# Will this change to a Trainium2 kernel pass its check?

The kernel runs 3 model parts in a row (aimv2, helium, llama1b) on the 8 cores of one Trainium2 chip. It is written with Tile and Bass and kept as a source tree under src/, which a build step joins into one file. The check builds it, runs it in the instruction-level simulator with the race detector on, and compares the outputs with a reference. The source before the change passes.

## The change

~~~diff
--- a/src/aimv2/loads.py
+++ b/src/aimv2/loads.py
@@ -1,31 +1,28 @@
-from src.aimv2.config import KT, TILES
+from src.aimv2.config import TILES
+from src.common import gains
 from src.common.types import P, ds
 def load_entry(k, p):
-    ins = k.ins
-    x = ins["aimv2_x"]
-    rows = [(f"x{t}", p.x[t], p.x[t][:], x[t * P : (t + 1) * P, :]) for t in range(TILES)]
-    gains = [
-        ("gains", k.gains.raw, k.gains.raw[0:8, :], ins["aimv2_g_a"][:].rearrange("(k p) -> k p", p=P)),
-        ("gains", k.gains.raw, k.gains.raw[8:16, :], ins["aimv2_g_m"][:].rearrange("(k p) -> k p", p=P)),
-        ("gains", k.gains.raw, k.gains.raw[16:32, :], ins["helium_g_a"][:].rearrange("(k p) -> k p", p=P)),
-        ("gains", k.gains.raw, k.gains.raw[32:48, :], ins["llama1b_g_a"][:].rearrange("(k p) -> k p", p=P)),
-    ]
+    ins, x = k.ins, k.ins["aimv2_x"]
+    rows = [(p.x[t], p.x[t][:], x[t * P : (t + 1) * P, :]) for t in range(TILES)]
+    first = gains.loads(k, k.gains.first, gains.FIRST)
     projections = []
     for part, w in enumerate((p.w1a, p.w1b)):
         for i, name in enumerate(("aimv2_w_q", "aimv2_w_k", "aimv2_w_v")):
             src = ins[name][part * 512 : part * 512 + 512, :].rearrange("(k p) c -> p k c", p=P)
-            projections.append(("w1", w, w[:, :, i, :], src))
-    k.stream.load("load_entry", rows[:1] + gains + rows[1:] + projections)
+            projections.append((w, w[:, :, i, :], src))
+    k.stream.load("load_entry", rows + first, ("sync", "scalar"))
+    k.stream.load("load_qkv", projections)
 def load_rest(k, p):
     ins = k.ins
     own = ins["aimv2_x"][:, ds(k.pid * P, P)].rearrange("(t p) c -> p t c", p=P)
     k.nc.sync.dma_start(p.xs[:], own)
     down = ins["aimv2_w_down"]
     k.stream.load("load_mlp", [
-        ("wo", p.wo, p.wo[:], ins["aimv2_w_o"][:, :].rearrange("(k p) c -> p k c", p=P)),
-        ("wg", p.wg, p.wg[:], ins["aimv2_w_gate"][:, :].rearrange("(k p) c -> p k c", p=P)),
-        ("wu", p.wu, p.wu[:], ins["aimv2_w_up"][:, :].rearrange("(k p) c -> p k c", p=P)),
-        ("wd", p.wd, p.wd[:, 0:2, :], down[0 : 2 * P, :].rearrange("(k p) c -> p k c", p=P)),
-        ("wd", p.wd, p.wd[0:96, 2, :], down[2 * P :, :]),
+        (p.wo, p.wo[:], ins["aimv2_w_o"][:, :].rearrange("(k p) c -> p k c", p=P)),
+        (p.wg, p.wg[:], ins["aimv2_w_gate"][:, :].rearrange("(k p) c -> p k c", p=P)),
+        (p.wu, p.wu[:], ins["aimv2_w_up"][:, :].rearrange("(k p) c -> p k c", p=P)),
+        (p.wd, p.wd[:, 0:2, :], down[0 : 2 * P, :].rearrange("(k p) c -> p k c", p=P)),
+        (p.wd, p.wd[0:96, 2, :], down[2 * P :, :]),
+        *gains.loads(k, k.gains.second, gains.SECOND),
     ])
 
--- a/src/aimv2/mlp_up.py
+++ b/src/aimv2/mlp_up.py
@@ -5,7 +5,7 @@
 GATE, UP, TURN = (4, 6), (5, 7), (0, 1)
 def gains(k, p, lane, w, tiles):
     for i in tiles:
-        g = k.consts.gains[:, GAIN_M + i : GAIN_M + i + 1]
+        g = k.consts.gains1[:, GAIN_M + i : GAIN_M + i + 1]
         if lane is k.act:
             n = lane.add(k.nc.scalar.activation(w[:, i, :], w[:, i, :], ACT.Copy, scale=g))
         else:
--- a/src/aimv2/qkv.py
+++ b/src/aimv2/qkv.py
@@ -6,7 +6,7 @@
     values = v[:].rearrange("p (t c) -> p t c", t=TILES)
     for i in range(KT):
         w = (p.w1a, p.w1b)[i // 4][:, i % 4, :, :]
-        gain = k.consts.gains[:, i : i + 1]
+        gain = k.consts.gains1[:, i : i + 1]
         n = dve.add(nc.vector.tensor_scalar(w, w, gain, None, ALU.mult))
         pe.wait(n)
         one = dict(start=i == 0, stop=i == KT - 1)
--- a/src/common/consts.py
+++ b/src/common/consts.py
@@ -14,7 +14,8 @@
     "zeros": ([P, P], BF16),
     "identf": ([P, P], F32),
     "exponent": ([P, 4], F32),
-    "gains": ([P, 48], F32),
+    "gains1": ([P, 16], F32),
+    "gains2": ([P, 32], F32),
 }
 class Consts:
     def __init__(self, arena_, touched):
--- a/src/common/gains.py
+++ b/src/common/gains.py
@@ -1,14 +1,23 @@
 from src.common.arena import wide
 from src.common.types import BF16, P
-ROWS = 48
+FIRST = (("aimv2_g_a", 8), ("aimv2_g_m", 8))
+SECOND = (("helium_g_a", 16), ("llama1b_g_a", 16))
 class Gains:
     def __init__(self, arena_, at, end):
-        self.raw, self.end = arena_.place("gain_rows", [ROWS, P], BF16, at, end)
-def turn(k, number):
-    nc, raw, bank = k.nc, k.gains.raw, k.bank[number]
-    n = k.pe.add(nc.tensor.transpose(wide(bank)[:, 0:ROWS], raw[:], k.consts.ident[0:ROWS, 0:ROWS]))
+        self.first, at = arena_.place("gain_rows1", [16, P], BF16, at, end)
+        self.second, self.end = arena_.place("gain_rows2", [32, P], BF16, at, end)
+def loads(k, raw, inputs):
+    out, row = [], 0
+    for name, n in inputs:
+        out.append((raw, raw[row : row + n, :], k.ins[name][:].rearrange("(k p) -> k p", p=P)))
+        row += n
+    return out
+def turn(k, number, raw, columns):
+    nc, bank, rows = k.nc, k.bank[number], raw.shape[0]
+    k.take(k.pe, number)
+    n = k.pe.add(nc.tensor.transpose(wide(bank)[:, 0:rows], raw[:], k.consts.ident[0:rows, 0:rows]))
     k.pe.over(raw)
     k.dve.wait(n)
-    k.dve.add(nc.vector.tensor_copy(k.consts.gains[:], wide(bank)[:, 0:ROWS]))
+    k.give(k.dve.add(nc.vector.tensor_copy(columns[:], wide(bank)[:, 0:rows])), number)
     k.dve.over(bank)
 
--- a/src/common/stream.py
+++ b/src/common/stream.py
@@ -3,17 +3,14 @@
     def __init__(self, tc):
         self.tc, self.nc = tc, tc.nc
         self.ring = [tc.alloc_semaphore(f"load{i}") for i in range(RING)]
-        self.count = [0] * RING
-        self.next, self.at = 0, {}
-    def load(self, name, loads):
-        done = {}
+        self.next = 0
+    def load(self, name, loads, queues=("sync",)):
+        done, count = {}, {}
         with self.tc.tile_critical(name=name, done=done):
-            for key, tensor, dst, src in loads:
+            for j, (tensor, dst, src) in enumerate(loads):
                 i = self.next % RING
                 self.next += 1
-                self.count[i] += 16
-                self.nc.sync.dma_start(dst, src).then_inc(self.ring[i], 16)
-                seen = sum(16 for s, _ in done if s is self.ring[i])
-                done.setdefault((self.ring[i], seen + 16), []).append(tensor[:])
-                self.at.setdefault(key, []).append(i)
+                count[i] = count.get(i, 0) + 16
+                getattr(self.nc, queues[j % len(queues)]).dma_start(dst, src).then_inc(self.ring[i], 16)
+                done.setdefault((self.ring[i], count[i]), []).append(tensor[:])
 
--- a/src/helium/config.py
+++ b/src/helium/config.py
@@ -6,7 +6,7 @@
 COLUMNS = 512
 EPS = 1e-06
 SCALE = 0.088388348
-GAIN = 16
+GAIN = 0
 STAT = 1
 def z_tile(a, t):
     return a.zR[t], a.zR[t][:]
--- a/src/helium/loads.py
+++ b/src/helium/loads.py
@@ -6,9 +6,9 @@
     for w, first in ((b.wqkv, 0), (b.wtwin, 1024)):
         for c, n, name in ((0, HEADS * P, "helium_w_q"), (HEADS * P, P, "helium_w_k"), (HEADS * P + P, P, "helium_w_v")):
             src = ins[name][first : first + 1024, :].rearrange("(k p) c -> p k c", p=P)
-            loads.append(("wqkv", w, w[:, :, c : c + n], src))
+            loads.append((w, w[:, :, c : c + n], src))
     for raw, name in ((b.cosn, "helium_cos"), (b.sinn, "helium_sin")):
-        loads.append(("tables", raw, raw[:], ins[name][:, :].rearrange("(t p) c -> p t c", p=P)))
-    loads.append(("wo", b.wo, b.wo[:], ins["helium_w_o"][:, :].rearrange("(k p) c -> p k c", p=P)))
+        loads.append((raw, raw[:], ins[name][:, :].rearrange("(t p) c -> p t c", p=P)))
+    loads.append((b.wo, b.wo[:], ins["helium_w_o"][:, :].rearrange("(k p) c -> p k c", p=P)))
     k.stream.load("load_helium", loads)
 
--- a/src/helium/weights.py
+++ b/src/helium/weights.py
@@ -2,7 +2,7 @@
 from src.helium.config import GAIN
 def add_up(k, b, tiles):
     for i in tiles:
-        low, high = (k.consts.gains[:, GAIN + j : GAIN + j + 1] for j in (i, i + 8))
+        low, high = (k.consts.gains2[:, GAIN + j : GAIN + j + 1] for j in (i, i + 8))
         n = k.act.add(k.nc.scalar.activation(b.wtwin[:, i, :], b.wtwin[:, i, :], ACT.Copy, scale=high))
         k.dve.wait(n)
         b.at["added", i] = k.dve.add(k.nc.vector.scalar_tensor_tensor(
--- a/src/llama1b/config.py
+++ b/src/llama1b/config.py
@@ -8,6 +8,6 @@
 OUT = 256
 EPS = 1e-06
 SCALE = 0.125
-GAIN = 32
+GAIN = 16
 STAT = 2
 
--- a/src/llama1b/enter.py
+++ b/src/llama1b/enter.py
@@ -17,7 +17,7 @@
     k.exchange.gather(c.xR[:], c.xs[:], "R p j c -> S p R j c")
 def gain(k, c):
     x = c.xR[:].rearrange("p r j c -> p (r j) c")
-    columns = k.consts.gains[:, GAIN : GAIN + KT].unsqueeze(2).to_broadcast([P, KT, SEQS])
+    columns = k.consts.gains2[:, GAIN : GAIN + KT].unsqueeze(2).to_broadcast([P, KT, SEQS])
     c.at["gained"] = k.dve.add(k.nc.vector.tensor_tensor(c.xg[:], x, columns, ALU.mult))
     k.dve.over(c.xg)
     c.at["squared"] = k.dve.add(k.nc.vector.tensor_tensor(c.sq[:], x, x, ALU.mult))
--- a/src/llama1b/loads.py
+++ b/src/llama1b/loads.py
@@ -4,17 +4,17 @@
     def source(name):
         return k.ins[name][:, 0, :, :].rearrange("b (p t) e -> p b t e", p=P)
     k.stream.load("load_cache", [
-        ("kc", c.kc, c.kc[:], source("llama1b_k_past")),
-        ("vc", c.vc, c.vc[:], source("llama1b_v_past")),
+        (c.kc, c.kc[:], source("llama1b_k_past")),
+        (c.vc, c.vc[:], source("llama1b_v_past")),
     ])
 def load_weights(k, c):
     ins, loads = k.ins, []
     for first, n, name in ((0, HEADS * HEAD, "q"), (HEADS * HEAD, HEAD, "k"), ((HEADS + 1) * HEAD, HEAD, "v")):
         src = ins[f"llama1b_w_{name}"][:, :].rearrange("(k p) c -> p k c", p=P)
         for w, tiles in ((c.wqkv[0], slice(0, FIRST)), (c.wqkv[1], slice(FIRST, KT))):
-            loads.append(("wqkv", w, w[:, :, first : first + n], src[:, tiles, :]))
+            loads.append((w, w[:, :, first : first + n], src[:, tiles, :]))
     for raw, name in ((c.cosn, "cos"), (c.sinn, "sin")):
-        loads.append(("tables", raw, raw[:], ins[f"llama1b_{name}"][0:1, :].to_broadcast([SEQS, 32])))
-    loads.append(("wo", c.wo, c.wo[:], ins["llama1b_w_o"][:, :].rearrange("(k p) c -> p k c", p=P)))
+        loads.append((raw, raw[:], ins[f"llama1b_{name}"][0:1, :].to_broadcast([SEQS, 32])))
+    loads.append((c.wo, c.wo[:], ins["llama1b_w_o"][:, :].rearrange("(k p) c -> p k c", p=P)))
     k.stream.load("load_llama1b", loads)
 
--- a/src/schedule.py
+++ b/src/schedule.py
@@ -43,8 +43,8 @@
     return [
         (consts.first,),
         (a_loads.load_entry, a),
-        (gains.turn, 7),
         (a_norm.run, a),
+        (gains.turn, 7, k.gains.first, k.consts.gains1),
         (a_loads.load_rest, a),
         (consts.rest,),
         (a_qkv.run, a),
@@ -67,6 +67,7 @@
         (o, a, t3), (o_send, a, t3), (o, a, t0), (o_send, a, t0),
         (a_up.squares, a, t2), (sums, a, t2), (roots, a, t2),
         (u, a, t2, 0), (turn, a, t1), (u, a, t2, 1), (act, a, t2), (down, a, t1), (a_down.send, a, t1),
+        (gains.turn, 1, k.gains.second, k.consts.gains2),
         (h_weights.add_up, b, range(4)),
         (a_up.squares, a, t3), (sums, a, t3), (roots, a, t3),
         (u, a, t3, 0), (turn, a, t2), (u, a, t3, 1), (act, a, t3), (down, a, t2), (a_down.send, a, t2),
~~~

## Review

The change splits the gain tile, moves gains.turn, and spreads load_entry over two queues. In which order does src/schedule.py run its steps, and which steps stand before and after the two gains.turn places?

~~~text
$ cat -n src/schedule.py | sed -n '1,80p'
1	from contextlib import ExitStack
2	from src.aimv2 import attention as a_att
3	from src.aimv2 import fold as a_fold
4	from src.aimv2 import loads as a_loads
5	from src.aimv2 import mlp_down as a_down
6	from src.aimv2 import mlp_up as a_up
7	from src.aimv2 import norm as a_norm
8	from src.aimv2 import plan as a_plan
9	from src.aimv2 import project as a_project
10	from src.aimv2 import qkv as a_qkv
11	from src.common import arena, consts, exchange, gains
12	from src.common.core import Core
13	from src.common.play import play
14	from src.helium import attention as h_att
15	from src.helium import loads as h_loads
16	from src.helium import norm as h_norm
17	from src.helium import plan as h_plan
18	from src.helium import project as h_project
19	from src.helium import qkv as h_qkv
20	from src.helium import weights as h_weights
21	from src.llama1b import cache as l_cache
22	from src.llama1b import enter as l_enter
23	from src.llama1b import loads as l_loads
24	from src.llama1b import mix as l_mix
25	from src.llama1b import plan as l_plan
26	from src.llama1b import project as l_project
27	from src.llama1b import qkv as l_qkv
28	from src.llama1b import scores as l_scores
29	def run(tc, ins, outs):
30	    with ExitStack() as stack:
31	        k = Core(tc, ins, outs, stack)
32	        k.pid = k.nc.sync.partition_id()
33	        a = a_plan.Plan(k.arena)
34	        b = h_plan.Plan(k.arena, a.receive_end)
35	        c = l_plan.Plan(k.arena, b.work_end, b.receive_end)
36	        k.gains = gains.Gains(k.arena, k.consts.end, arena.CONSTS_END)
37	        k.own_slot = (k.nc.vector.partition_id() % 4) * 2
38	        with exchange.opened(tc, a.received + b.received + c.received, 32) as k.exchange, tc.manual_schedule():
39	            play(k, "enter", enter(k, a))
40	            play(k, "aimv2", aimv2(k, a, b, c))
41	            play(k, "helium", helium(k, a, b, c))
42	def enter(k, a):
43	    return [
44	        (consts.first,),
45	        (a_loads.load_entry, a),
46	        (gains.turn, 7),
47	        (a_norm.run, a),
48	        (a_loads.load_rest, a),
49	        (consts.rest,),
50	        (a_qkv.run, a),
51	    ]
52	def aimv2(k, a, b, c):
53	    t1, t2, t3, t0 = 1, 2, 3, 0
54	    s, w, m, m_send = a_att.scores, a_att.weights, a_att.mix, a_att.send
55	    o, o_send = a_project.run, a_project.send
56	    steps = [
57	        (s, a, t1), (s, a, t2), (w, a, t1), (s, a, t3), (w, a, t2), (m, a, t1), (m_send, a, t1),
58	        (s, a, t0), (w, a, t3), (m, a, t2), (m_send, a, t2), (w, a, t0),
59	        (o, a, t1), (o_send, a, t1), (m, a, t3), (m_send, a, t3), (o, a, t2), (o_send, a, t2), (m, a, t0), (m_send, a, t0),
60	        (h_loads.load_all, b),
61	        (a_up.gains, a, k.dve, a.wg, range(8)), (a_up.gains, a, k.dve, a.wu, range(4)), (a_up.gains, a, k.act, a.wu, range(4, 8)),
62	        (a_up.squares, a, t1),
63	    ]
64	    u, sums, roots, act, turn, down = a_up.products, a_up.sums, a_up.roots, a_up.activate, a_up.turn, a_down.run
65	    steps += [
66	        (u, a, t1, 0), (u, a, t1, 1), (sums, a, t1), (roots, a, t1), (act, a, t1),
67	        (o, a, t3), (o_send, a, t3), (o, a, t0), (o_send, a, t0),
68	        (a_up.squares, a, t2), (sums, a, t2), (roots, a, t2),
69	        (u, a, t2, 0), (turn, a, t1), (u, a, t2, 1), (act, a, t2), (down, a, t1), (a_down.send, a, t1),
70	        (h_weights.add_up, b, range(4)),
71	        (a_up.squares, a, t3), (sums, a, t3), (roots, a, t3),
72	        (u, a, t3, 0), (turn, a, t2), (u, a, t3, 1), (act, a, t3), (down, a, t2), (a_down.send, a, t2),
73	        (h_weights.add_up, b, range(4, 8)), (h_weights.angles, b),
74	        (a_fold.run, a, t1), (a_fold.send, a, t1), (a_fold.rows, a, t1), (a_fold.send_rows, a, t1),
75	        (l_loads.load_cache, c), (l_loads.load_weights, c),
76	        (a_up.squares, a, t0), (sums, a, t0), (roots, a, t0),
77	        (turn, a, t3), (down, a, t3), (a_down.send, a, t3),
78	        (a_fold.run, a, t2), (a_fold.send, a, t2), (a_fold.rows, a, t2), (a_fold.send_rows, a, t2),
79	    ]
80	    return steps
~~~

Lines 42 to 79 give the enter order, with gains.turn on bank 7 before a_norm.run, and the aimv2 list, where the changed list puts the second turn on bank 1 after a_down.send of t1. The schedule shows gains.turn placed in a manual schedule with numbered banks. How do take and give work in src/common/core.py?

~~~text
$ cat -n src/common/core.py | sed -n '1,20p'
1	from src.common.arena import Arena
2	from src.common.consts import Consts
3	from src.common.lanes import Lanes
4	from src.common.stream import Stream
5	class Core(Lanes):
6	    def __init__(self, tc, ins, outs, stack):
7	        super().__init__(tc)
8	        self.nc, self.ins, self.outs = tc.nc, ins, outs
9	        self.arena = Arena(tc.nc, stack)
10	        self.bank = self.arena.bank
11	        self.consts = Consts(self.arena, self.touched)
12	        self.stream = Stream(tc)
13	        self.exchange = None
14	        self.held = {}
15	    def take(self, lane, *names):
16	        lane.wait(*(self.held.get(name) for name in names))
17	    def give(self, mark, *names):
18	        for name in names:
19	            self.held[name] = mark
20	        return mark
~~~

src/common/core.py shows take as a wait on the mark held under a name and give as the setting of it. How do wait, add, over and touched in src/common/lanes.py turn these marks into semaphores?

~~~text
$ cat -n src/common/lanes.py | sed -n '1,45p'
1	from contextlib import contextmanager
2	from dataclasses import dataclass
3	@dataclass(frozen=True)
4	class Mark:
5	    lane: "Lane"
6	    section: int
7	    n: int
8	class Lane:
9	    def __init__(self, tc, engine, name):
10	        self.engine, self.sem = engine, tc.alloc_semaphore(name)
11	        self.n, self.section, self.done = 0, 0, None
12	    def begin(self, section, done):
13	        self.n, self.section, self.done = 0, section, done
14	    def add(self, inst):
15	        inst.then_inc(self.sem, 1)
16	        self.n += 1
17	        return Mark(self, self.section, self.n)
18	    def wait(self, *marks):
19	        for m in marks:
20	            if m is not None and m.section == self.section:
21	                self.engine.wait_ge(m.lane.sem, m.n)
22	    def over(self, *tensors):
23	        self.done.setdefault((self.sem, self.n), []).extend(t[:] for t in tensors)
24	class Lanes:
25	    def __init__(self, tc):
26	        nc = tc.nc
27	        self.tc, self.sections = tc, 0
28	        self.touched = {}
29	        self.pe = Lane(tc, nc.tensor, "pe")
30	        self.act = Lane(tc, nc.scalar, "act")
31	        self.dve = Lane(tc, nc.vector, "dve")
32	        self.pool = Lane(tc, nc.gpsimd, "pool")
33	        self.all = (self.pe, self.act, self.dve, self.pool)
34	    @contextmanager
35	    def section(self, name):
36	        self.sections += 1
37	        self.touched.clear()
38	        done = {}
39	        for lane in self.all:
40	            lane.begin(self.sections, done)
41	        with self.tc.tile_critical(name=name, done=done):
42	            yield
43	            for lane in self.all:
44	                if lane.n:
45	                    lane.over(*self.touched.values())
~~~

src/common/lanes.py lines 18 to 21 issue a wait only for a mark of the present section, and over records tensors under a semaphore and count. How does src/common/play.py cut steps into sections, and are stream loads steps inside or outside them?

~~~text
$ cat -n src/common/play.py | sed -n '1,18p'
1	OUTSIDE = ("send", "store", "load")
2	def play(k, name, steps):
3	    inside, count = [], 0
4	    def flush():
5	        nonlocal count
6	        if inside:
7	            with k.section(f"{name}{count}"):
8	                for fn, *args in inside:
9	                    fn(k, *args)
10	            inside.clear()
11	            count += 1
12	    for step in steps:
13	        if step[0].__name__.split("__")[-1].startswith(OUTSIDE):
14	            flush()
15	            step[0](k, *step[1:])
16	        else:
17	            inside.append(step)
18	    flush()
~~~

src/common/play.py puts every step whose name does not begin with send, store or load into one section up to the next such step. Hazards so far: gains2 read in the section that writes it, banks 7 and 1, load counts. Does Consts add any wait?

~~~text
$ cat -n src/common/consts.py | sed -n '1,50p'
1	from src.common import arena
2	from src.common.types import ALU, BF16, F32, P
3	NEG = -(2.0**100)
4	STAT = (2.0**-8, 2.0**-10, 2.0**-11)
5	PLACES = {
6	    "ident": ([P, P], BF16),
7	    "ones": ([P, P], BF16),
8	    "causal": ([P, P], BF16),
9	    "swap": ([P, P], BF16),
10	    "pick": ([P, 16], BF16),
11	    "own_key": ([64, 16], BF16),
12	    "upper": ([64, P], BF16),
13	    "stat": ([P, 4], BF16),
14	    "zeros": ([P, P], BF16),
15	    "identf": ([P, P], F32),
16	    "exponent": ([P, 4], F32),
17	    "gains": ([P, 48], F32),
18	}
19	class Consts:
20	    def __init__(self, arena_, touched):
21	        self.tensors, self.end = arena_.lay(PLACES, arena.CONSTS, arena.CONSTS_END)
22	        self.touched = touched
23	    def __getattr__(self, name):
24	        tensor = self.__dict__["tensors"][name]
25	        self.touched[name] = tensor
26	        return tensor
27	def first(k):
28	    nc, c = k.nc, k.consts
29	    n = k.dve.add(nc.vector.memset(c.ones[:], 1.0))
30	    k.pool.wait(n)
31	    k.pool.add(nc.gpsimd.affine_select(c.ident[:], c.ones[:], [[-1, P]], ALU.is_equal, 0.0, base=0, channel_multiplier=1))
32	    k.pool.add(nc.gpsimd.memset(c.exponent[:], -0.5))
33	def rest(k):
34	    nc, c = k.nc, k.consts
35	    g = nc.gpsimd
36	    k.pool.add(g.memset(c.zeros[:], 0.0))
37	    for i, value in enumerate(STAT):
38	        k.pool.add(g.memset(c.stat[:, i : i + 1], value))
39	    n = k.pool.add(g.tensor_scalar(c.swap[:], c.ones[:], -1.0, None, ALU.mult))
40	    k.pool.wait(n)
41	    k.pool.add(g.affine_select(c.causal[:], c.zeros[:], [[-1, P]], ALU.is_ge, NEG, base=0, channel_multiplier=1))
42	    pairs = c.swap[:].rearrange("p (i s) -> p i s", s=2)
43	    k.pool.add(g.affine_select(pairs[:, :, 0], pairs[:, :, 0], [[-2, 64]], ALU.is_equal, 0.0, base=-1, channel_multiplier=1))
44	    k.pool.add(g.affine_select(pairs[:, :, 1], c.ones[:, 0:64], [[-2, 64]], ALU.is_equal, 0.0, base=0, channel_multiplier=1))
45	    k.pool.add(g.affine_select(c.pick[:], c.ones[:, 0:16], [[-2, 16]], ALU.is_equal, 0.0, base=-1, channel_multiplier=1))
46	    k.pool.add(g.affine_select(c.upper[:], c.ones[0:64, :], [[-1, P]], ALU.is_equal, 0.0, base=64, channel_multiplier=1))
47	    n = k.pool.add(g.affine_select(c.own_key[:], c.zeros[0:64, 0:16], [[-4, 16]], ALU.is_ge, NEG, base=0, channel_multiplier=1))
48	    k.pool.wait(n)
49	    k.pool.add(g.affine_select(c.own_key[:], c.own_key[:], [[4, 16]], ALU.is_ge, NEG, base=3, channel_multiplier=-1))
50	    k.pool.add(g.tensor_copy(c.identf[:], c.ident[:]))
~~~

src/common/consts.py lines 23 to 26 record a tile as touched only when the attribute is fetched, which src/schedule.py would do for gains1 at list time. For the gains2 hazard, which engine reads the gain columns first in src/helium/weights.py, and does that engine wait for anything before it?

~~~text
$ cat -n src/helium/weights.py | sed -n '1,16p'
1	from src.common.types import ACT, ALU
2	from src.helium.config import GAIN
3	def add_up(k, b, tiles):
4	    for i in tiles:
5	        low, high = (k.consts.gains[:, GAIN + j : GAIN + j + 1] for j in (i, i + 8))
6	        n = k.act.add(k.nc.scalar.activation(b.wtwin[:, i, :], b.wtwin[:, i, :], ACT.Copy, scale=high))
7	        k.dve.wait(n)
8	        b.at["added", i] = k.dve.add(k.nc.vector.scalar_tensor_tensor(
9	            b.wqkv[:, i, :], b.wqkv[:, i, :], low, b.wtwin[:, i, :], ALU.mult, ALU.add))
10	    k.dve.over(b.wqkv, b.wtwin)
11	def angles(k, b):
12	    g = k.nc.gpsimd
13	    for wide, raw in ((b.cosf, b.cosn), (b.sinf, b.sinn)):
14	        for s in range(2):
15	            k.pool.add(g.tensor_copy(wide[:, :, :, s], raw[:]))
16	    k.pool.over(b.cosn, b.sinn, b.cosf, b.sinf)
~~~

src/helium/weights.py line 6 puts the activation on k.act with scale high. What do the pages under docs say on tile_critical, its done argument and the waits of a section on earlier sections?

~~~text
$ grep -rnE 'tile_critical|done=' docs
(library or docs, not printed)
~~~

The search pointed to lines 118 to 160 of docs/trainium-docs/programming-models/02-tile.md. What do those doc lines say of waits inside a section, of tiles left out of done, and of semaphore counts shared between sections?

~~~text
$ cat -n docs/trainium-docs/programming-models/02-tile.md | sed -n '116,176p'
(library or docs, not printed)
~~~

By line 118 a body gets no waits from Tile between its own instructions. Under done=, line 153 orders each of them behind what was done before the section on its own operands, and by line 160 a hand-placed tensor missing from done keeps the drains in place. For the bank 1 hazard, which banks do sums and turn in src/aimv2/mlp_up.py take, and do these wait for the mark that the second gains.turn gives?

~~~text
$ cat -n src/aimv2/mlp_up.py | sed -n '1,79p'
1	from src.aimv2.config import EPS, GAIN_M, HID, HIDDEN, KT, STAT, turn_of
2	from src.common import matmul, norms
3	from src.common.arena import wide
4	from src.common.types import ACT, ALU, P
5	GATE, UP, TURN = (4, 6), (5, 7), (0, 1)
6	def gains(k, p, lane, w, tiles):
7	    for i in tiles:
8	        g = k.consts.gains[:, GAIN_M + i : GAIN_M + i + 1]
9	        if lane is k.act:
10	            n = lane.add(k.nc.scalar.activation(w[:, i, :], w[:, i, :], ACT.Copy, scale=g))
11	        else:
12	            n = lane.add(lane.engine.tensor_scalar(w[:, i, :], w[:, i, :], g, None, ALU.mult))
13	        p.at["gained", id(w), i] = n
14	    lane.over(w)
15	def squares(k, p, t):
16	    x = p.x1R[t]
17	    p.at["squared", t] = k.dve.add(k.nc.vector.tensor_tensor(p.sq[t][:], x[:], x[:], ALU.mult))
18	    k.dve.over(x, p.sq[t])
19	def products(k, p, t, part):
20	    nc, i = k.nc, turn_of(t) % 2
21	    gate, up = k.bank[GATE[i]], k.bank[UP[i]]
22	    if part == 0:
23	        k.take(k.pe, GATE[i], UP[i])
24	    for j in range(part * KT // 2, (part + 1) * KT // 2):
25	        one = dict(start=j == 0, stop=j == KT - 1)
26	        k.pe.wait(p.at.get(("gained", id(p.wg), j)), p.at.get(("gained", id(p.wu), j)))
27	        nc.tensor.matmul(gate[:, 0:HIDDEN], p.x1R[t][:, j, :], p.wg[:, j, :], **one)
28	        inst = nc.tensor.matmul(up[:, 0:HIDDEN], p.x1R[t][:, j, :], p.wu[:, j, :], **one)
29	    p.at["multiplied", t] = k.pe.add(inst)
30	    k.pe.over(p.x1R[t], p.wg, p.wu, gate, up)
31	def sums(k, p, t):
32	    number = TURN[turn_of(t) % 2]
33	    bank = k.bank[number]
34	    k.take(k.pe, number)
35	    k.pe.wait(p.at["squared", t])
36	    column = k.consts.stat[:, STAT : STAT + 1]
37	    p.at["summed", t] = k.pe.add(matmul.accumulate(k.nc, bank[:, 0:1], [(p.sq[t][:, j, :], column) for j in range(KT)]))
38	    k.pe.over(p.sq[t], bank)
39	def roots(k, p, t):
40	    nc, number = k.nc, TURN[turn_of(t) % 2]
41	    bank = k.bank[number]
42	    k.dve.wait(p.at["summed", t])
43	    n = k.give(k.dve.add(norms.add_eps(nc.vector, p.mean[t][:], bank[:, 0:1], 4 * EPS)), number)
44	    k.dve.over(bank)
45	    k.pool.wait(n)
46	    n = p.at["rooted", t] = k.pool.add(norms.inverse_root(k, p.rh[t][:], p.mean[t][:]))
47	    k.pool.over(p.mean[t])
48	    k.dve.wait(n)
49	    p.at["halved", t] = k.dve.add(norms.twice_square(nc, p.c[t][:], p.rh[t][:]))
50	    k.dve.over(p.rh[t], p.c[t])
51	def activate(k, p, t):
52	    nc, i = k.nc, turn_of(t) % 2
53	    gate, up = k.bank[GATE[i]], k.bank[UP[i]]
54	    k.take(k.act, ("tanh", i))
55	    k.act.wait(p.at["multiplied", t], p.at["rooted", t])
56	    n = k.act.add(nc.scalar.activation(p.tanh[i][:], gate[:, 0:HIDDEN], ACT.Tanh, scale=p.rh[t][:]))
57	    k.act.over(p.rh[t])
58	    k.take(k.dve, ("gate", i), ("hid", i))
59	    k.dve.wait(n)
60	    n = k.dve.add(nc.vector.scalar_tensor_tensor(p.gate[i][:], p.tanh[i][:], 1.0, gate[:, 0:HIDDEN], ALU.add, ALU.mult))
61	    k.give(n, GATE[i], ("tanh", i))
62	    k.dve.over(gate, p.tanh[i])
63	    k.dve.wait(n, p.at["halved", t])
64	    n = k.dve.add(nc.vector.scalar_tensor_tensor(p.hid[i][:], up[:, 0:HIDDEN], p.c[t][:], p.gate[i][:], ALU.mult, ALU.mult))
65	    p.at["hidden", t] = k.give(n, UP[i], ("gate", i))
66	    k.dve.over(up, p.gate[i], p.c[t], p.hid[i])
67	def turn(k, p, t):
68	    nc, i = k.nc, turn_of(t) % 2
69	    bank = k.bank[TURN[i]]
70	    out = wide(bank)[:, 0 : 3 * P].rearrange("p (j c) -> p j c", j=3)
71	    k.take(k.pe, TURN[i])
72	    k.pe.wait(p.at["hidden", t])
73	    n = k.pe.add(matmul.turn_blocks(nc, out, p.hid[i], k.consts.ident, HID))
74	    k.give(n, ("hid", i))
75	    k.pe.over(p.hid[i])
76	    k.act.wait(n)
77	    k.act.add(nc.scalar.copy(p.hidT[t][:, 0:2, :], out[:, 0:2, :]))
78	    p.at["turned", t] = k.give(k.act.add(nc.scalar.copy(p.hidT[t][0:96, 2, :], out[0:96, 2, :])), TURN[i])
79	    k.act.over(bank, p.hidT[t])
~~~

The mlp_up lines settle bank 1 inside the section. Does src/aimv2/norm.py use bank 7, the bank of the first gains.turn now standing behind it?

~~~text
$ cat -n src/aimv2/norm.py | sed -n '1,28p'
1	from src.aimv2.config import EPS, KT, TILES, WIDTH
2	from src.common import matmul, norms
3	from src.common.arena import wide
4	from src.common.types import P
5	def run(k, p):
6	    nc, act, dve, pool, pe = k.nc, k.act, k.dve, k.pool, k.pe
7	    squared = [act.add(norms.square_rows(nc, p.h[t][:], p.ssq[t][:], p.x[t][:], WIDTH)) for t in range(TILES)]
8	    turned = []
9	    def copy_out(lane, copy, t):
10	        lane.wait(turned[t])
11	        lane.add(copy(p.hT[:, :, t * P : (t + 1) * P], wide(k.bank[t])[:].rearrange("p (k c) -> p k c", k=KT)))
12	        lane.over(k.bank[t], p.hT)
13	    for t in range(TILES):
14	        pool.wait(squared[t])
15	        n = pool.add(norms.add_eps(nc.gpsimd, p.ssq[t][:], p.ssq[t][:], EPS))
16	        pool.wait(n)
17	        n = pool.add(norms.inverse_root(k, p.r[t][:], p.ssq[t][:]))
18	        pool.over(p.ssq[t])
19	        dve.wait(n)
20	        n = dve.add(norms.scale_rows(nc, nc.vector, p.h[t][:], p.x[t][:], p.r[t][:]))
21	        dve.over(p.x[t], p.r[t])
22	        pe.wait(n)
23	        out = wide(k.bank[t])[:].rearrange("p (k c) -> p k c", k=KT)
24	        turned.append(pe.add(matmul.turn_blocks(nc, out, p.h[t], k.consts.ident, matmul.even_blocks(KT))))
25	        pe.over(p.h[t])
26	        if t:
27	            copy_out(dve, nc.vector.tensor_copy, t - 1)
28	    copy_out(act, nc.scalar.copy, TILES - 1)
~~~

src/aimv2/mlp_up.py lines 32 to 34 and 71 show sums and turn taking their bank before use, and src/aimv2/norm.py uses banks 0 to 3 for its tiles. For the bank hazard, which banks does src/aimv2/mlp_down.py use, and does act or vector work stand there?

~~~text
$ cat -n src/aimv2/mlp_down.py | sed -n '1,22p'
1	from src.aimv2.config import HID
2	from src.common import matmul
3	from src.common.types import P
4	BANKS = (2, 3)
5	def run(k, p, t):
6	    nc = k.nc
7	    k.pe.wait(p.at["turned", t])
8	    for g, (lane, copy) in enumerate(((k.act, nc.scalar.copy), (k.dve, nc.vector.tensor_copy))):
9	        bank = k.bank[BANKS[g]]
10	        k.take(k.pe, BANKS[g])
11	        for i in range(4):
12	            c = (4 * g + i) * P
13	            pairs = [(p.wd[0:w, j, c : c + P], p.hidT[t][0:w, j, :]) for j, (_, w) in enumerate(HID)]
14	            inst = matmul.accumulate(nc, bank[:, i * P : (i + 1) * P], pairs)
15	        n = k.pe.add(inst)
16	        lane.wait(n)
17	        n = lane.add(copy(p.dns[t][:, 4 * g : 4 * g + 4, :], bank[:].rearrange("p (i c) -> p i c", i=4)))
18	        k.give(n, BANKS[g])
19	        lane.over(bank, p.dns[t])
20	    k.pe.over(p.wd, p.hidT[t])
21	def send(k, p, t):
22	    k.exchange.scatter(p.dnR[t][:], p.dns[t][:], "R p S c -> S p R c")
~~~

mlp_down uses banks 2 and 3. For gains2, act reads it with no wait on the vector copy. How does the simulator treat bytes that hold no value yet?

~~~text
$ grep -rnE 'uninit_|_uninit|require_finite|nan_init|init_nan|uninitialized|before (it|they) (is|are|was|were) written|unwritten (byte|memory|SBUF|sbuf|element)' lib/concourse
(library or docs, not printed)
~~~

The search pointed to lines 453 to 465 of lib/concourse/bass_interp_rust.pyi, where a default check makes a read of unwritten bytes raise. By line 153 of the Tile page act's read of wtwin also stands behind the load of wtwin; how late that load ends was not shown. Does the changed kernel stop on the gains2 read of act?

## Verdict

1. The change splits the gain rows and columns, puts load_entry on two queues, and turns the second rows right before h_weights.add_up.
2. Before, gains.turn ran in an enter section and add_up in a later aimv2 section, so Tile ordered the write of gains before the read.
3. Now src/common/play.py lines 12 to 18 put the turn and add_up in one section behind a_down.send. The Tile page, line 118, says that Tile puts no waits between the instructions of one body.
4. In src/helium/weights.py line 6 act reads gains2 as scale with no wait on the vector copy; the vector engine waits for act at line 7, not the reverse. The turn makes the vector copy wait for its PE transpose. Nothing orders the copy before act's read.
5. In src/aimv2/mlp_down.py lines 8 to 17 act copies the first half and the vector engine the second, so act likely arrives first and reads gains2 unwritten. The simulator raises on unwritten bytes by default. How late the wtwin load ends stays open.
6. Bank 1: src/aimv2/mlp_up.py lines 34 and 71 take it. Bank 7: src/aimv2/norm.py uses banks by tile number.
7. gains1 is fetched at list time, and src/common/lanes.py line 37 clears touched, so it is left out of done; line 160 of the page then keeps drains. A hang from those drains was not fully closed. Ring counts restart per section, as line 147 allows.

Forecast: bad read.

## The check

~~~text
tile_stack_aimv2_helium_llama1b.py: 42 modules, 1376 lines
E   concourse.bass_interp.WorkerFailure: Worker process crashed during simulation: 1 (exit code 1), 2 (exit code 1), 3 (exit code 1), 4 (exit code 1), 5 (exit code 1), 6 (exit code 1), 7 (exit code 1), 8 (exit code 1)
E   Worker 1 raised RuntimeError: Attempt to read data for sbuf tensor timed_kernel/gains2_106 (id: 19) accessed memory that's uninitialized [len(self.mem_ids) = 237]
E   caused by RuntimeError: in instruction I-995: OpDebugInfo(OpDebugInfoData { op_name: None, tensorizer_id: None, filename: Some("tile_stack_aimv2_helium_llama1b.py"), lineno: Some(926), bass_funcname: Some("helium_weights__add_up"), kernel_name: Some("test_tile_stack_aimv2_helium_llama1b:timed_kernel"), 
E   (The other workers' errors are in this exception's `raised`, and on stderr.)
1 failed
~~~

## Finding the cause

The run stopped on an unwritten read of gains2 in helium_weights__add_up, as forecast. Does check.log name the engine and the instruction, or print a warning on drains kept for a tile left out of done?

~~~text
$ grep -rnE 'engine|Activation|drain|left out|leaves out|warn|WARN|Race|I-995' check.log
1:WARNING: tile_critical section (traced at src/common/lanes.py:41) still waits and drains, because done= leaves out timed_kernel/gains1_105
18:RuntimeError: in instruction I-995: OpDebugInfo(OpDebugInfoData { op_name: None, tensorizer_id: None, filename: Some("tile_stack_aimv2_helium_llama1b.py"), lineno: Some(926), bass_funcname: Some("helium_weights__add_up"), kernel_name: Some("test_tile_stack_aimv2_helium_llama1b:time
36:RuntimeError: in instruction I-995: OpDebugInfo(OpDebugInfoData { op_name: None, tensorizer_id: None, filename: Some("tile_stack_aimv2_helium_llama1b.py"), lineno: Some(926), bass_funcname: Some("helium_weights__add_up"), kernel_name: Some("test_tile_stack_aimv2_helium_llama1b:time
54:RuntimeError: in instruction I-995: OpDebugInfo(OpDebugInfoData { op_name: None, tensorizer_id: None, filename: Some("tile_stack_aimv2_helium_llama1b.py"), lineno: Some(926), bass_funcname: Some("helium_weights__add_up"), kernel_name: Some("test_tile_stack_aimv2_helium_llama1b:time
72:RuntimeError: in instruction I-995: OpDebugInfo(OpDebugInfoData { op_name: None, tensorizer_id: None, filename: Some("tile_stack_aimv2_helium_llama1b.py"), lineno: Some(926), bass_funcname: Some("helium_weights__add_up"), kernel_name: Some("test_tile_stack_aimv2_helium_llama1b:time
90:RuntimeError: in instruction I-995: OpDebugInfo(OpDebugInfoData { op_name: None, tensorizer_id: None, filename: Some("tile_stack_aimv2_helium_llama1b.py"), lineno: Some(926), bass_funcname: Some("helium_weights__add_up"), kernel_name: Some("test_tile_stack_aimv2_helium_llama1b:time
108:RuntimeError: in instruction I-995: OpDebugInfo(OpDebugInfoData { op_name: None, tensorizer_id: None, filename: Some("tile_stack_aimv2_helium_llama1b.py"), lineno: Some(926), bass_funcname: Some("helium_weights__add_up"), kernel_name: Some("test_tile_stack_aimv2_helium_llama1b:tim
126:RuntimeError: in instruction I-995: OpDebugInfo(OpDebugInfoData { op_name: None, tensorizer_id: None, filename: Some("tile_stack_aimv2_helium_llama1b.py"), lineno: Some(926), bass_funcname: Some("helium_weights__add_up"), kernel_name: Some("test_tile_stack_aimv2_helium_llama1b:tim
144:RuntimeError: in instruction I-995: OpDebugInfo(OpDebugInfoData { op_name: None, tensorizer_id: None, filename: Some("tile_stack_aimv2_helium_llama1b.py"), lineno: Some(926), bass_funcname: Some("helium_weights__add_up"), kernel_name: Some("test_tile_stack_aimv2_helium_llama1b:tim
[cut]
~~~

Which lines of src/common/gains.py as it now stands write columns, and what mark do they leave for act?

~~~text
$ cat -n src/common/gains.py | sed -n '1,23p'
1	from src.common.arena import wide
2	from src.common.types import BF16, P
3	FIRST = (("aimv2_g_a", 8), ("aimv2_g_m", 8))
4	SECOND = (("helium_g_a", 16), ("llama1b_g_a", 16))
5	class Gains:
6	    def __init__(self, arena_, at, end):
7	        self.first, at = arena_.place("gain_rows1", [16, P], BF16, at, end)
8	        self.second, self.end = arena_.place("gain_rows2", [32, P], BF16, at, end)
9	def loads(k, raw, inputs):
10	    out, row = [], 0
11	    for name, n in inputs:
12	        out.append((raw, raw[row : row + n, :], k.ins[name][:].rearrange("(k p) -> k p", p=P)))
13	        row += n
14	    return out
15	def turn(k, number, raw, columns):
16	    nc, bank, rows = k.nc, k.bank[number], raw.shape[0]
17	    k.take(k.pe, number)
18	    n = k.pe.add(nc.tensor.transpose(wide(bank)[:, 0:rows], raw[:], k.consts.ident[0:rows, 0:rows]))
19	    k.pe.over(raw)
20	    k.dve.wait(n)
21	    k.give(k.dve.add(nc.vector.tensor_copy(columns[:], wide(bank)[:, 0:rows])), number)
22	    k.dve.over(bank)
~~~

The printed lines name add_up and gains2 but not the engine; line 1 of check.log warns that done leaves out gains1, which costs drains and did not stop this run. src/common/gains.py line 21 gives the vector mark to the bank alone. Does a wait of act on that mark let the kernel pass?

The message names a read of gains2 in helium_weights__add_up on uninitialized bytes. The changed list in src/schedule.py puts gains.turn with k.consts.gains2 directly before h_weights.add_up, in one section that opens after a_down.send. In that section the PE transposes the rows, the vector engine waits for it and copies the columns (src/common/gains.py lines 18 to 21). The mark of the copy is given to the bank number alone. In src/helium/weights.py line 6 act reads gains2 as scale with no wait on the copy, and Tile adds none between the instructions of one body. Act therefore likely runs ahead of the copy. Before the change the turn stood in an enter section, and Tile ordered add_up's reads of the columns behind it.

~~~diff
--- a/src/common/gains.py
+++ b/src/common/gains.py
@@ -18,6 +18,7 @@
     n = k.pe.add(nc.tensor.transpose(wide(bank)[:, 0:rows], raw[:], k.consts.ident[0:rows, 0:rows]))
     k.pe.over(raw)
     k.dve.wait(n)
-    k.give(k.dve.add(nc.vector.tensor_copy(columns[:], wide(bank)[:, 0:rows])), number)
+    n = k.give(k.dve.add(nc.vector.tensor_copy(columns[:], wide(bank)[:, 0:rows])), number)
+    k.act.wait(n)
     k.dve.over(bank)
 
~~~

The kernel should pass: act waits for the vector copy of gains2, and the vector reads in add_up follow through their wait on act. The wait of the first turn stands behind act's last copy of a_norm.run in that section and holds up nothing else there. The drain warning for gains1 likely remains.

~~~text
tile_stack_aimv2_helium_llama1b.py: 42 modules, 1377 lines
Relative error of output 0 in the simulator: 4.038e-03
Relative error of output 1 in the simulator: 6.257e-03
Relative error of output 2 in the simulator: 7.531e-03
1 passed
~~~

## Why

The changed src/schedule.py puts gains.turn for gains2 directly before h_weights.add_up, and src/common/play.py gathers both into one section. In src/common/gains.py the vector engine copies the columns into gains2 and gives its mark to the bank number alone. In src/helium/weights.py act reads gains2 as scale, with no wait on that copy. The check stopped in helium_weights__add_up on uninitialized bytes of gains2. With k.act.wait(n) added after the copy in gains.turn, as the single patch, the kernel passed, which bears out the missing order.

In these runs, add_up's read of the gain columns held where the copy stood in an earlier section, or in the same section with act waiting on its mark, and failed where it shared the section without that wait.

Read before the verdict: src/schedule.py:1-80, src/common/core.py:1-20, src/common/lanes.py:1-45, src/common/play.py:1-18, src/common/consts.py:1-50, src/helium/weights.py:1-16, docs/trainium-docs/programming-models/02-tile.md:116-176, src/aimv2/mlp_up.py:1-79, src/aimv2/norm.py:1-28, src/aimv2/mlp_down.py:1-22.
